# Will this change to a Trainium2 kernel pass its check?

The kernel runs 3 model parts in a row (granite350, mixerl, yuan) on the 8 cores of one Trainium2 chip. It is written with Tile and Bass and kept as a source tree under src/, which a build step joins into one file. The check builds it, runs it in the instruction-level simulator with the race detector on, and compares the outputs with a reference. The source before the change passes.

## The change

~~~diff
--- a/src/common/stream.py
+++ b/src/common/stream.py
@@ -21,11 +21,16 @@
                         eng.dma_start(out=out, in_=src).then_inc(sem, 16)
                     done.setdefault((sem, 16 * len(copies)), []).extend([tile[:], *(b[:] for b in (*behind, *sent))])
                     behind = sent = ()
+    def place(self, n):
+        name, shape, parts, slot = self.plan[n]
+        if name not in self.tiles:
+            self.tiles[name] = self.arena.place(name, shape, BF, SLOT * slot)
+        return self.tiles[name]
     def _upto(self, last):
         name = None
         while name != last:
             name, shape, parts, slot = self.plan[self.n]
-            tile = self.tiles[name] = self.arena.place(name, shape, BF, SLOT * slot)
+            tile = self.place(self.n)
             yield self.nc.sync, tile, self.sems[self.n % RINGS], [(part(tile), src) for src, part in parts]
             self.n += 1
 
--- a/src/granite350/attention.py
+++ b/src/granite350/attention.py
@@ -16,6 +16,7 @@
     st.vx_ready = keys.values(S, nc, k)
     for t in scores.ORDER:
         scores.unit(S, nc, k, 0, t)
+    project(S, nc, k)
     S.pe.wait(*st.ready[1][0])
     scores.rows(S, nc, k, 0)
     nothing = lambda: None
@@ -23,9 +24,9 @@
         u = [lambda t=t: scores.unit(S, nc, k, kv + 1, t) for t in scores.ORDER]
         rows = lambda: scores.rows(S, nc, k, kv + 1)
         between = [
-            [nothing, lambda: project(S, nc, k), u[0], u[1], lambda: (u[2](), u[3]()), rows],
-            [lambda: turn(S, nc, k), u[0], u[1], u[2], u[3], rows],
-            [u[0], u[1], u[2], u[3], rows, nothing],
+            [nothing, u[0], u[1], lambda: (u[2](), u[3]()), rows, nothing],
+            [nothing, lambda: turn(S, nc, k), u[0], u[1], lambda: (u[2](), u[3]()), rows],
+            [nothing, u[0], u[1], lambda: (u[2](), u[3]()), rows, nothing],
             [nothing, lambda: flip(S, nc, k, 0), nothing, nothing, nothing, nothing],
         ][kv]
         probs.head(S, nc, k, kv, between)
@@ -36,9 +37,9 @@
     S.leave(S.pool, m.qr, m.q2, m.rope_a, m.rope_b, k.cos, k.sin)
 def project(S, nc, k):
     st = k.attn
-    S.pe.wait(S.dve, st.max_done[3])
-    st.bank3, st.rotated = query.second(S, nc, k, 3)
-    st.ready[1].append(st.bank3)
+    emptied, st.rotated = query.second(S, nc, k, 5)
+    st.ready[1].append(emptied)
+    st.exp_done[-1] = emptied[1]
 def turn(S, nc, k):
     st = k.attn
     S.pe.wait(S.dve, st.max_done[7])
--- a/src/schedule.py
+++ b/src/schedule.py
@@ -95,9 +95,12 @@
             mixer_fold.run(S, nc, k)
             between(S, nc, k)
         fold(k, 4, 5)
+        k.stream.batch("m_down", behind=(m.xt, m.ht), sent=(m.hn,))
         with k.beats.section("mixer_tokens") as S:
             tokens.run(S, nc, k)
         ex.send(m.x2full[:].bitcast(I32), m.x2b[:].bitcast(I32), repeat="R p f -> S p R f")
+        with k.beats.section("yuan_pad") as S:
+            hidden.pad_weights(S, nc, k)
         fold(k, 5, 6)
         waiting(k, 6, 60)
         k.stream.batch("y_down2", behind=(m.x2full,), sent=(m.x2b,))
@@ -114,7 +117,7 @@
         with k.beats.section("mixer_second_down") as S:
             channels.second_down(S, nc, k)
         ex.send(flat(m.got[1]), flat(m.part[1], True), rearrange="R p (S f) -> S p R f")
-        waiting(k, 7, 24)
+        waiting(k, 7, 44)
         with k.beats.section("yuan_hidden") as S:
             yuan_norm.turn(S, nc, k)
             hidden.run(S, nc, k)
--- a/src/yuan/hidden.py
+++ b/src/yuan/hidden.py
@@ -8,28 +8,32 @@
     w = [k.stream.tiles[f"y_in{i}"] for i in range(8)]
     for mark in k.yT_ready:
         S.pe.wait(*mark)
-    def products(b):
+    def product(b, q):
         a, n = C.HID[b]
         if b >= 2:
             S.pe.wait(S.dve, k.hid_done[b - 2])
-        outs = [ar.bank(2 * (b % 2) + q)[0:n, 0:256] for q in range(2)]
-        marks.append([accumulate(S, nc, out, [(w[i][:, q, a : a + n], m.yT[:, i, :]) for i in range(8)]) for q, out in enumerate(outs)])
-    products(0)
-    products(1)
+        out = ar.bank(2 * (b % 2) + q)[0:n, 0:256]
+        marks.append(accumulate(S, nc, out, [(w[i][:, q, a : a + n], m.yT[:, i, :]) for i in range(8)]))
+    pad_units(S, nc, k)
+    S.dve.wait(S.pool, S.pool.n)
+    for b, q in ((0, 0), (0, 1), (1, 0)):
+        product(b, q)
     norm.factors(S, nc, k)
+    product(1, 1)
     S.dve.wait(S.act, k.rb_ready)
     for b, (a, n) in enumerate(C.HID):
         gate, up = (ar.bank(2 * (b % 2) + q)[0:n, 0:256] for q in range(2))
         tg, tu, sg = (x[b % 2][0:n, :] for x in (m.tg, m.tu, m.sg))
-        S.dve.wait(S.pe, marks[b][0])
+        S.dve.wait(S.pe, marks[2 * b])
         S.act.wait(S.dve, S.dve.mark(nc.vector.tensor_tensor(tg, gate, m.rb[0:n, :], op=ALU.mult)))
         s = S.act.mark(nc.scalar.activation(sg, tg, ACT.Silu))
-        S.dve.wait(S.pe, marks[b][1])
+        S.dve.wait(S.pe, marks[2 * b + 1])
         S.dve.settle(nc.vector.tensor_tensor(tu, up, m.rb[0:n, :], op=ALU.mult))
         S.dve.wait(S.act, s)
         k.hid_done.append(S.dve.mark(nc.vector.tensor_tensor(m.hid[0:n, b, :], tu, sg, op=ALU.mult)))
         if b + 2 < len(C.HID):
-            products(b + 2)
+            for q in range(2):
+                product(b + 2, q)
     S.leave(S.pe, m.yT, *w, *ar.pairs[0:2])
     S.leave(S.act, *m.sg, *m.tg)
     S.leave(S.dve, m.rb, m.hid, *m.tg, *m.tu, *m.sg, *ar.pairs[0:2])
@@ -42,7 +46,7 @@
             w = k.stream.tiles[f"y_down{b // 2}"]
             if t == 0:
                 S.pe.wait(S.dve, k.hid_done[b])
-            pairs.append((m.hid[0:n, b, 128 * t : 128 * t + 128], w[0:n, b % 2, 512 * q : 512 * q + 512]))
+            pairs.append((m.hid[:, b, 128 * t : 128 * t + 128], w[:, b % 2, 512 * q : 512 * q + 512]))
         p = accumulate(S, nc, bank, pairs)
         line, copy = ((S.act, nc.scalar.copy), (S.dve, nc.vector.tensor_copy))[q % 2]
         line.wait(S.pe, p)
@@ -51,4 +55,15 @@
     S.leave(S.pe, m.hid, *[k.stream.tiles[f"y_down{i}"] for i in range(3)], *pairs)
     S.leave(S.act, m.part[t], *pairs)
     S.leave(S.dve, m.part[t], *pairs)
+def pad_weights(S, nc, k):
+    w = k.stream.place(len(k.stream.plan) - 1)
+    _zeros(S, nc, w[:, 1, :])
+    S.leave(S.pool, w)
+def pad_units(S, nc, k):
+    _zeros(S, nc, k.y.hid[:, 5, :])
+    S.leave(S.pool, k.y.hid)
+def _zeros(S, nc, rows):
+    S.pool.wait(S.pool, S.pool.n)
+    for a, b in ((32, 64), (64, 128)):
+        S.pool.settle(nc.gpsimd.memset(rows[a:b], 0.0))
 
~~~

## Review

The diff adds Stream.place and calls it out of order for the last plan entry, from pad_weights in src/yuan/hidden.py. Which rings, semaphores and waits does src/common/stream.py use around the changed _upto, and how are behind and sent turned into ordering?

~~~text
$ cat -n src/common/stream.py | sed -n '1,60p'
1	from src.common.arena import SLOT, SLOTS
2	from src.common.types import BF
3	RINGS = 16
4	class Stream:
5	    def __init__(self, arena, tc):
6	        self.tc, self.nc, self.arena, self.n, self.batches = tc, tc.nc, arena, 0, 0
7	        self.sems = [tc.alloc_semaphore(f"ring{i}") for i in range(RINGS)]
8	        self.plan, self.tiles = [], {}
9	    def add(self, name, shape, parts, slot=None):
10	        self.plan.append((name, shape, parts, len(self.plan) % SLOTS if slot is None else slot))
11	    def batch(self, *items, behind=(), sent=()):
12	        self.batches += 1
13	        done = {}
14	        with self.tc.tile_critical(name=f"stream{self.batches}", done=done):
15	            if behind:
16	                self.nc.sync.keepalive_nop([self.nc.sync.lower_ap(b[:]) for b in behind])
17	                self.nc.sync.clobber_nop([self.nc.sync.lower_ap(b[:]) for b in sent])
18	            for item in items:
19	                for eng, tile, sem, copies in self._upto(item) if isinstance(item, str) else [item]:
20	                    for out, src in copies:
21	                        eng.dma_start(out=out, in_=src).then_inc(sem, 16)
22	                    done.setdefault((sem, 16 * len(copies)), []).extend([tile[:], *(b[:] for b in (*behind, *sent))])
23	                    behind = sent = ()
24	    def _upto(self, last):
25	        name = None
26	        while name != last:
27	            name, shape, parts, slot = self.plan[self.n]
28	            tile = self.tiles[name] = self.arena.place(name, shape, BF, SLOT * slot)
29	            yield self.nc.sync, tile, self.sems[self.n % RINGS], [(part(tile), src) for src, part in parts]
30	            self.n += 1
~~~

Stream.batch at lines 15-23 attaches behind and sent to the first streamed tile only, and line 29 picks the semaphore by plan index modulo 16. The diff moves m_down ahead of tokens in src/schedule.py. Which batches, sections and sends stand around the new lines there, and where did m_down stream before?

~~~text
$ cat -n src/schedule.py | sed -n '68,147p'
68	        ex.send(g.vall[:], g.v[:], repeat="R (j i) f -> S (R i) j f", sizes={"i": 16})
69	        with k.beats.section("granite_query") as S:
70	            query.first(S, nc, k)
71	        k.stream.batch("w_q1", "w_o1", gains[1], rows, *own, "y_in1", behind=(g.kall, g.vall), sent=(g.kr, g.v))
72	        with k.beats.section("granite_own") as S:
73	            attention.run(S, nc, k)
74	            mixout.run(S, nc, k)
75	            mlp.own(S, nc, k)
76	        ex.pair(g.xr[:], g.xo[:])
77	        k.stream.batch("y_in4", behind=(g.xr,), sent=(g.xo,))
78	        with k.beats.section("granite_other") as S:
79	            mlp.carry(k)
80	            S.act.wait(S.dve, c.turn_rows(S, nc, k.arena.bank(3)))
81	            mlp.hidden(S, nc, k, 1, lambda: yuan_fold.run(S, nc, k, (0, 1)))
82	            mlp.down(S, nc, k, lambda: yuan_fold.run(S, nc, k, (2, 3)))
83	        k.stream.batch("y_in5")
84	        ex.pair(g.got[:], g.part[:])
85	        with k.beats.section("granite_rest") as S:
86	            mlp.rest(S, nc, k)
87	        with k.beats.section("granite_output") as S:
88	            mlp.output(S, nc, k)
89	        early = slice(0, granite_config.EARLY)
90	        ex.send(m.xt[:], g.y0[early, :], rearrange="R (j i) (S f) -> S (R i) j f", sizes={"i": 16})
91	        with k.beats.section("mixer_hand") as S:
92	            hand.run(S, nc, k)
93	        ex.send(m.ht[:], m.hn[early, :], rearrange="R (j i) (S f) -> S (R i) j f", sizes={"i": 16})
94	        with k.beats.section("mixer_wait") as S:
95	            mixer_fold.run(S, nc, k)
96	            between(S, nc, k)
97	        fold(k, 4, 5)
98	        with k.beats.section("mixer_tokens") as S:
99	            tokens.run(S, nc, k)
100	        ex.send(m.x2full[:].bitcast(I32), m.x2b[:].bitcast(I32), repeat="R p f -> S p R f")
101	        fold(k, 5, 6)
102	        waiting(k, 6, 60)
103	        k.stream.batch("y_down2", behind=(m.x2full,), sent=(m.x2b,))
104	        with k.beats.section("mixer_channels") as S:
105	            channels.first(S, nc, k)
106	        ex.send(flat(m.got[0]), flat(m.part[0], True), rearrange="R p (S f) -> S p R f")
107	        with k.beats.section("mixer_second_up") as S:
108	            channels.second_up(S, nc, k)
109	        fold(k, 6, 8)
110	        waiting(k, 6, 40)
111	        with k.beats.section("mixer_output0") as S:
112	            output.run(S, nc, k, 0)
113	        ex.send(flat(m.y1[0]), m.y1o[0][:].rearrange("p j f -> p (j f)"), repeat="R p f -> S p R f")
114	        with k.beats.section("mixer_second_down") as S:
115	            channels.second_down(S, nc, k)
116	        ex.send(flat(m.got[1]), flat(m.part[1], True), rearrange="R p (S f) -> S p R f")
117	        waiting(k, 7, 24)
118	        with k.beats.section("yuan_hidden") as S:
119	            yuan_norm.turn(S, nc, k)
120	            hidden.run(S, nc, k)
121	            hidden.down(S, nc, k, 0)
122	        ex.gather(y.y0[:], g.y0[:])
123	        for t in range(2):
124	            nc.sync.dma_start(out=y.res[:, t, :], in_=m.y1[0][:, bass.ds((k.pid_sp % 4) * 2, 2), t, :])
125	        ex.send(y.got[0][:], y.part[0][:], rearrange="R p (S f) -> S p R f")
126	        with k.beats.section("mixer_output1") as S:
127	            output.run(S, nc, k, 1)
128	        ex.send(flat(m.y1[1]), m.y1o[1][:].rearrange("p j f -> p (j f)"), repeat="R p f -> S p R f")
129	        with k.beats.section("yuan_down1") as S:
130	            hidden.down(S, nc, k, 1)
131	        ex.send(y.got[1][:], y.part[1][:], rearrange="R p (S f) -> S p R f")
132	        for t in range(2):
133	            with k.beats.section(f"yuan_output{t}") as S:
134	                yuan_output.run(S, nc, k, t)
135	            ex.gather(y.y2[t][:], y.out[t][:])
136	        with tc.If(k.pid_sp == 0):
137	            store(nc, k, outs)
138	def between(S, nc, k):
139	    c = k.consts
140	    S.pool.mark(nc.gpsimd.tensor_copy(c.ident32[:], c.ident[:]))
141	    S.leave(S.pool, c.ident, c.ident32)
142	    warm.beat(S, nc, k, 6, 16)
143	def waiting(k, bank, count):
144	    with k.beats.section(f"warm{k.beats.k}") as S:
145	        warm.beat(S, k.nc, k, bank, count)
146	def fold(k, a, b):
147	    with k.beats.section(f"yuan_fold{a}") as S:
~~~

Lines 98-103 show that m_down had no batch of its own, so y_down2 carried it behind x2full. The changed pad section runs before that batch and takes the last plan entry. Where are the plan entries added, and with which slots?

~~~text
$ grep -rnE 'stream\.(add|batch|plan|tiles|place)|\badd\(|m_down|y_down|SLOTS?\b|HID\b|plan\.run' src
src/schedule.py:46:    mixer_plan.loads(k.stream, mw, "m_down")
src/schedule.py:64:        k.stream.batch(gains[0], front.own_rows(k, "x", g.x), "wkv", cos, sin, "w_q0")
src/schedule.py:71:        k.stream.batch("w_q1", "w_o1", gains[1], rows, *own, "y_in1", behind=(g.kall, g.vall), sent=(g.kr, g.v))
src/schedule.py:77:        k.stream.batch("y_in4", behind=(g.xr,), sent=(g.xo,))
src/schedule.py:83:        k.stream.batch("y_in5")
src/schedule.py:103:        k.stream.batch("y_down2", behind=(m.x2full,), sent=(m.x2b,))
src/common/arena.py:2:SLOT, SLOTS = 8192, 13
src/common/stream.py:1:from src.common.arena import SLOT, SLOTS
src/common/stream.py:9:    def add(self, name, shape, parts, slot=None):
src/common/stream.py:10:        self.plan.append((name, shape, parts, len(self.plan) % SLOTS if slot is None else slot))
src/common/stream.py:28:            tile = self.tiles[name] = self.arena.place(name, shape, BF, SLOT * slot)
src/granite350/query.py:13:    S.leave(S.pe, m.hT, m.qr, k.consts.ident, k.consts.zeros, ar.pairs[0], ar.pairs[2], ar.pairs[3], k.stream.tiles["w_q0"])
src/granite350/query.py:27:    wq = k.stream.tiles[f"w_q{n}"]
src/granite350/config.py:1:DIM, HID, KV, GROUPS, HEAD = 1024, 2048, 4, 4, 64
src/granite350/mlp.py:12:    S.leave(S.pe, m.xs, *[k.stream.tiles[f"{w}{h}"] for w in ("w_gate", "w_up") for h in range(2)], *ar.pairs)
src/granite350/mlp.py:24:            S.leave(S.pe, *[k.stream.tiles[f"{name}{h}"] for h in range(2)])
src/granite350/mlp.py:34:        w = k.stream.tiles[f"{name}{h}"]
src/granite350/mlp.py:66:        w = k.stream.tiles[f"w_down{f}"]
src/granite350/mlp.py:87:    S.leave(S.pe, m.xr, m.hidT, *m.hid, k.consts.ident, *[k.stream.tiles[f"w_down{h}"] for h in range(2)], *ar.pairs)
src/granite350/mlp.py:95:    S.leave(S.pe, m.hidT, *[k.stream.tiles[f"w_down{h}"] for h in range(2)], ar.pairs[2])
src/granite350/front.py:37:    wkv = k.stream.tiles["wkv"]
src/granite350/mixout.py:16:        wo = k.stream.tiles[f"w_o{kp}"]
src/granite350/mixout.py:20:    S.leave(S.pe, *[k.stream.tiles[f"w_o{n}"] for n in range(2)])
src/granite350/plan.py:49:    stream.add("wkv", [128, 2, 8, 256], kv)
src/granite350/plan.py:52:        stream.add(f"w_q{n}", [128, 8, 512], parts)
src/granite350/plan.py:55:        stream.add(f"w_o{kp}", [128, 4, 1024], [(wo[kp, kv], lambda t, kv=kv: t[64 * kv : 64 * kv + 64]) for kv in range(2)])
src/granite350/plan.py:58:            stream.add(f"{name}{h}", [128, 4, 1024], [(rows(name, h), lambda t: t[:])])
src/granite350/plan.py:61:        stream.add(f"w_down{f}", [128, 4, 1024], [(down[f], lambda t: t[:])])
src/granite350/attention.py:33:    S.leave(S.pe, m.hT, k.stream.tiles["w_q1"], m.kall, m.kT, m.qT, m.mrow, m.vx, m.qr, m.mixN, c.ident, c.mask, c.maskT, c.zeros, *m.p)
src/build.py:29:            out.add(n.name)
src/build.py:36:                out.add(n.id)
src/build.py:38:                out.add(n.name)
src/build.py:90:            top and self.strong.add(home)
src/build.py:96:                top and self.strong.add(home)
src/build.py:176:        seen.add(a)
src/build.py:182:        begun.add(name)
src/mixerl/tokens.py:7:    w = k.stream.tiles["m_tok"]
src/mixerl/config.py:1:DIM, TOK_HID, HID = 1024, 512, 4096
src/mixerl/plan.py:35:        "m_down": ([128, 4, 1024], [(w["w_c0down"].rearrange("(k p) n -> p k n", p=128), lambda t: t[:])]),
src/mixerl/plan.py:38:        stream.add(name, *every[name])
(58 lines in all)
~~~

The list stopped at 40 of 58 lines before src/yuan, so the y_down slots stay open; it did show 13 slots of 8192 bytes by plan index, and m_down at src/mixerl/plan.py:35. Which mixer buffers and stream items does that file place, and at which addresses?

~~~text
$ cat -n src/mixerl/plan.py | sed -n '1,60p'
1	from types import SimpleNamespace
2	from src.common.arena import RECV
3	from src.common.types import BF, F32
4	def tensors(ar):
5	    def at(cell, name, shape, dtype=BF, at=0, wide=False):
6	        return ar.cell(cell, "m_" + name, shape, dtype, at, wide)
7	    def recv(at, name, shape):
8	        return ar.place("m_" + name, shape, BF, RECV + at)
9	    return SimpleNamespace(
10	        hn=at("x", "hn", [128, 1024]),
11	        hj=[at("kT", f"hj{i}", [128, 1024], at=2048 * i) for i in range(3)],
12	        hT=at("qT", "hT", [128, 8, 384], wide=True),
13	        gc=at("vx", "gc", [128, 4, 384]),
14	        x2b=at("vx", "x2b", [128, 420], at=3072),
15	        part=[at("rope_a", "part0", [128, 8, 2, 128]), at("hT", "part1", [128, 8, 1, 128])],
16	        gt=at("mixT", "gt", [128, 4, 128]),
17	        x2=at("part", "x2", [128, 3, 128], F32),
18	        y1o=[at("kr", "y1o0", [128, 2, 128]), at("v", "y1o1", [128, 1, 128])],
19	        small=at("small2", "small", [128, 64], F32),
20	        b_up=at("small2", "b_up", [128, 4], F32, 256),
21	        xt=recv(8192, "xt", [128, 3, 128]),
22	        ht=recv(8960, "ht", [128, 3, 128]),
23	        x2full=recv(9728, "x2full", [128, 8, 420]),
24	        got=[recv(16448, "got0", [128, 8, 2, 128]), recv(20544, "got1", [128, 8, 1, 128])],
25	        y1=[recv(22592, "y1a", [128, 8, 2, 128]), recv(26688, "y1b", [128, 8, 1, 128])],
26	    )
27	def loads(stream, w, *names):
28	    tok = [
29	        (w["w_tu0"].rearrange("(k p) n -> p k n", p=128), lambda t: t[:, 0:1536].rearrange("p (k n) -> p k n", k=3)),
30	        (w["w_td0"].rearrange("(k p) n -> p k n", p=128), lambda t: t[:, 1536:3072].rearrange("p (k n) -> p k n", k=4)),
31	    ]
32	    every = {
33	        "m_tok": ([128, 3072], tok),
34	        "m_up": ([128, 8, 512], [(w["w_c0up"].rearrange("(p k) n -> p k n", p=128), lambda t: t[:])]),
35	        "m_down": ([128, 4, 1024], [(w["w_c0down"].rearrange("(k p) n -> p k n", p=128), lambda t: t[:])]),
36	    }
37	    for name in names:
38	        stream.add(name, *every[name])
~~~

The same list also left out which file in src/yuan adds y_down0 to y_down2; from pad_weights, stream.place reaches the last plan entry alone. What slots, shapes, parts and tile places does src/yuan/plan.py hold?

~~~text
$ grep -rnE . src/yuan/plan.py
1:from types import SimpleNamespace
2:from src.common.arena import RECV
3:from src.common.types import BF, F32
4:from src.yuan import config as C
5:def tensors(ar):
6:    def at(cell, name, shape, dtype=BF, at=0):
7:        return ar.cell(cell, "y_" + name, shape, dtype, at)
8:    def recv(at, name, shape):
9:        return ar.place("y_" + name, shape, BF, RECV + at)
10:    return SimpleNamespace(
11:        yT=at("rope_b", "yT", [128, 8, 256]),
12:        rt=at("qr", "rt", [128, 2, 128], F32),
13:        rb=at("qr", "rb", [128, 256], F32, 1024),
14:        junk=[at("xs", "junk0", [128, 1024]), at("xo", "junk1", [128, 1024])],
15:        hid=at("vx", "hid", [128, 6, 256]),
16:        tg=[at("mixT", f"tg{i}", [128, 256], F32, 1024 * i) for i in range(2)],
17:        tu=[at("mixN", f"tu{i}", [128, 256], F32, 1024 * i) for i in range(2)],
18:        sg=[at("x", f"sg{i}", [128, 256], F32, 1024 * i) for i in range(2)],
19:        part=[at("kT", f"part{i}", [128, 2048], at=4096 * i) for i in range(2)],
20:        res=at("hT", "res", [128, 2, 256]),
21:        out=[at("kr", "out0", [128, 256]), at("v", "out1", [128, 256])],
22:        small=at("small", "small", [128, 8], F32),
23:        got=[recv(28736 + 4096 * i, f"got{i}", [128, 8, 256]) for i in range(2)],
24:        y0=recv(36928, "y0all", [128, 7, 1024]),
25:        y2=[recv(4096 * i, f"y2all{i}", [128, 7, 256]) for i in range(2)],
26:    )
27:def loads_in(stream, w, blocks):
28:    for i in blocks:
29:        parts = []
30:        for half in range(2):
31:            for q, name in enumerate(("w_gate", "w_up")):
32:                row = C.HALF * half + 128 * i
33:                parts.append((w[name][row : row + 128, :], lambda t, n=2 * half + q: t[:, n, :]))
34:        stream.add(f"y_in{i}", [128, 4, C.OWN], parts)
35:def loads_down(stream, w):
36:    for i in range(3):
37:        parts = []
38:        for q in range(2):
39:            a, n = C.HID[2 * i + q]
40:            parts.append((w["w_down"][a : a + n, :], lambda t, q=q, n=n: t[0:n, q, :]))
(41 lines in all)
~~~

src/yuan/plan.py puts hid in cell vx at bytes 0 to 3072, where src/mixerl/plan.py:13 puts gc, and src/mixerl/plan.py:14 puts x2b at 3072. Its down loads write rows 0 to n. Line 46 of src/schedule.py loads m_down: in which order is the whole plan made, so which slot and semaphore do m_down and the last entry take?

~~~text
$ cat -n src/schedule.py | sed -n '28,67p'
28	    yw = {n.removeprefix("yuan_"): v for n, v in ins.items() if n.startswith("yuan_")}
29	    k.pid_sp, k.pid_pool = nc.sync.partition_id(), nc.gpsimd.partition_id()
30	    k.g, k.m, k.y = granite_plan.tensors(ar), mixer_plan.tensors(ar), yuan_plan.tensors(ar)
31	    region = Region(ar, CONST, RECV)
32	    k.consts = c = Consts(region, granite_config.BIG)
33	    k.cos, k.sin = region("cos", [128, 32], BF, 2), region("sin", [128, 32], BF, 2)
34	    k.g_t, k.b_t, k.b_dn = (region(n, [128, 128], BF, 2) for n in ("g_t", "b_t", "b_dn"))
35	    k.b_c16 = region("b_c16", [128, 8], BF, 2)
36	    k.rows = {"g_t": (k.g_t, mw["g_t0"]), "b_t": (k.b_t, mw["b_t0"]), "b_dn": (k.b_dn, mw["b_c0down"])}
37	    k.g_a, k.g_m = (c.gain(k.w[n], granite_plan.ORDER) for n in ("g_a", "g_m"))
38	    k.g_c, k.b_c = (c.gain(mw[n], "(p k) -> p k") for n in ("g_c0", "b_c0"))
39	    k.b_tu, k.b_td, k.b_up, k.g_y = (c.turned(v) for v in (mw["b_tu0"], mw["b_td0"], mw["b_c0up"], yw["g_m"]))
40	    k.ss1, k.r1, k.ss2, k.r2 = (k.g.small[:, i : i + 1] for i in range(4))
41	    k.stream = Stream(ar, tc)
42	    granite_plan.loads(k.stream, k.w)
43	    yuan_plan.loads_in(k.stream, yw, range(0, 2))
44	    mixer_plan.loads(k.stream, mw, "m_tok", "m_up")
45	    yuan_plan.loads_in(k.stream, yw, range(2, 6))
46	    mixer_plan.loads(k.stream, mw, "m_down")
47	    yuan_plan.loads_in(k.stream, yw, range(6, 8))
48	    yuan_plan.loads_down(k.stream, yw)
49	    k.beats = Beats(tc)
50	    k.sems = {n: tc.alloc_semaphore(f"in_{n}") for n in ("x", "cos", "sin", "gains", "late", "rows", *k.rows)}
51	    return k
52	def run(tc, ins, outs):
53	    nc = tc.nc
54	    with ExitStack() as stack:
55	        k = setup(tc, ins, stack)
56	        g, m, y, c = k.g, k.m, k.y, k.consts
57	        buffers = [g.kall, g.vall, g.xr, g.got, m.xt, m.ht, m.x2full, *m.got, *m.y1, *y.got, y.y0, *y.y2]
58	        stack.enter_context(tc.manual_schedule())
59	        ex = Exchange(tc, stack, buffers, 16)
60	        gains = [(eng, c.gains[i], k.sems[n], list(c.gain_loads(2 * i, 2 * i + 2))) for i, (eng, n) in enumerate(((nc.scalar, "gains"), (nc.sync, "late")))]
61	        rows = (nc.sync, c.raw, k.sems["rows"], list(c.row_loads()))
62	        own = [(nc.sync, tile, k.sems[n], [(tile[:], src[:].unsqueeze(0).broadcast_to((128, 128)))]) for n, (tile, src) in k.rows.items()]
63	        cos, sin = (front.own_rows(k, n, t) for n, t in (("cos", k.cos), ("sin", k.sin)))
64	        k.stream.batch(gains[0], front.own_rows(k, "x", g.x), "wkv", cos, sin, "w_q0")
65	        with k.beats.section("granite_front") as S:
66	            front.run(S, nc, k)
67	        ex.send(g.kall[:], g.kr[:], repeat="R (j i) f -> S (R i) j f", sizes={"i": 16})
~~~

Lines 42-48 give the order, so a default slot for the last entry would be that of an early y_in tile unless src/yuan/plan.py:41 sets one. Which slot do the down loads pass, and what row counts n do the blocks in C.HID have, given zeros only in block 5 from row 32?

~~~text
$ grep -rnE 'stream|HID|HALF|OWN|m\.hid|y\.hid|\.x2b|\.gc\b|hid_done' src/yuan
src/yuan/norm.py:19:    k.r_ready = norms.rsqrt(S, nc, m.small[:, 2:4], m.small[:, 0:2], 1 / C.HALF, C.EPS, c.half[:].broadcast_to((128, 2)))
src/yuan/config.py:1:DIM, HALF, OWN = 2048, 1024, 688
src/yuan/config.py:4:HID = [(128 * i, min(128, OWN - 128 * i)) for i in range(6)]
src/yuan/plan.py:27:def loads_in(stream, w, blocks):
src/yuan/plan.py:32:                row = C.HALF * half + 128 * i
src/yuan/plan.py:34:        stream.add(f"y_in{i}", [128, 4, C.OWN], parts)
src/yuan/plan.py:35:def loads_down(stream, w):
src/yuan/plan.py:39:            a, n = C.HID[2 * i + q]
src/yuan/plan.py:41:        stream.add(f"y_down{i}", [128, 2, C.DIM], parts, slot=0 if i == 2 else None)
src/yuan/fold.py:4:        w = k.stream.tiles[f"y_in{i}"]
src/yuan/hidden.py:7:    k.hid_done, marks = [], []
src/yuan/hidden.py:8:    w = [k.stream.tiles[f"y_in{i}"] for i in range(8)]
src/yuan/hidden.py:12:        a, n = C.HID[b]
src/yuan/hidden.py:14:            S.pe.wait(S.dve, k.hid_done[b - 2])
src/yuan/hidden.py:21:    for b, (a, n) in enumerate(C.HID):
src/yuan/hidden.py:30:        k.hid_done.append(S.dve.mark(nc.vector.tensor_tensor(m.hid[0:n, b, :], tu, sg, op=ALU.mult)))
src/yuan/hidden.py:31:        if b + 2 < len(C.HID):
src/yuan/hidden.py:35:    S.leave(S.dve, m.rb, m.hid, *m.tg, *m.tu, *m.sg, *ar.pairs[0:2])
src/yuan/hidden.py:41:        for b, (a, n) in enumerate(C.HID):
src/yuan/hidden.py:42:            w = k.stream.tiles[f"y_down{b // 2}"]
src/yuan/hidden.py:44:                S.pe.wait(S.dve, k.hid_done[b])
src/yuan/hidden.py:45:            pairs.append((m.hid[0:n, b, 128 * t : 128 * t + 128], w[0:n, b % 2, 512 * q : 512 * q + 512]))
src/yuan/hidden.py:51:    S.leave(S.pe, m.hid, *[k.stream.tiles[f"y_down{i}"] for i in range(3)], *pairs)
~~~

Line 41 puts y_down2 in slot 0, plan index 24, and OWN 688 leaves n = 688 - 640 = 48 in block 5, so zeroed rows 32 to 64 overlap written rows 32 to 48. The diff also sets exp_done[-1] from query.second. Who fills and awaits exp_done and the banks in src/granite350?

~~~text
$ grep -rnE 'exp_done|max_done|bank3|ready\[|\.ready\b|rotated|(ar|arena)\.bank\(|between|def (second|turn|flip|unit|rows|head)\b|return \(?S\.' src/granite350
src/granite350/query.py:16:def second(S, nc, k, bank):
src/granite350/query.py:19:    emptied = S.act.mark(nc.scalar.activation(m.q2[:], k.arena.bank(bank), ACT.Copy, scale=k.r1))
src/granite350/query.py:25:    return (S.act, emptied), (S.pool, S.pool.mark(combine(nc.gpsimd, k, 1)))
src/granite350/query.py:28:    return accumulate(S, nc, k.arena.bank(bank), [(k.g.hT[:, i, :], wq[:, i, :]) for i in range(8)])
src/granite350/query.py:31:    return rope.products(nc, k, k.arena.bank(bank), k.g.rope_a[:, half], k.g.rope_b[:, half])
src/granite350/query.py:35:def turn(S, nc, k, kv, bank, ready):
src/granite350/query.py:38:    bank = k.arena.bank(bank).bitcast(BF)
src/granite350/probs.py:9:def head(S, nc, k, kv, between):
src/granite350/probs.py:13:        between[i]()
src/granite350/probs.py:17:    between[-1]()
src/granite350/probs.py:23:    bank = k.arena.bank(4 + q % 2)
src/granite350/probs.py:24:    S.pe.wait(S.act, st.exp_done.get(q - 2, 0))
src/granite350/probs.py:31:    st.exp_done[q] = S.act.mark(nc.scalar.activation(m.p[q % 4][:], bank, ACT.Exp, scale=C.SCORE_SCALE))
src/granite350/probs.py:34:    return k.arena.bank(6 + kv % 2)[:, 0:260].rearrange("p (t e) -> p t e", t=4)
src/granite350/probs.py:40:    S.pe.wait(S.act, st.exp_done[q])
src/granite350/mlp.py:35:        S.pe.wait(S.dve, ready[h])
src/granite350/mlp.py:37:            out = k.arena.bank(4 * b + 2 * q + n)
src/granite350/mlp.py:44:    bank = k.arena.bank(4 * (f // 2) + f % 2)
src/granite350/mlp.py:51:    bank = k.arena.bank(4 * (f // 2) + 2 + f % 2)
src/granite350/mlp.py:52:    k.hid_ready[f] = S.dve.mark(nc.vector.scalar_tensor_tensor(m.hid[f % 2][:], bank, factor, m.sg[f % 2][:], op0=ALU.mult, op1=ALU.mult))
src/granite350/mlp.py:53:def flip(S, nc, k, f):
src/granite350/mlp.py:55:    out = k.arena.bank(f).bitcast(BF)
src/granite350/mlp.py:56:    S.pe.wait(S.dve, k.hid_ready[f])
src/granite350/mlp.py:62:    k.hidT_ready[f] = (line, line.mark(copy(m.hidT[:, f].rearrange("p k t -> p (k t)"), out[:, 0:512])))
src/granite350/mlp.py:67:        S.pe.wait(*k.hidT_ready[2 * b + f])
src/granite350/mlp.py:69:        mark = accumulate(S, nc, k.arena.bank(4 + 2 * b + n), pairs, first=f == 0, last=f == 1)
src/granite350/mlp.py:79:    S.dve.mark(nc.vector.scalar_tensor_tensor(m.x1[:, 0:512], ar.bank(4), C.RESIDUAL, m.x1[:, 0:512], op0=ALU.mult, op1=ALU.add))
src/granite350/mlp.py:84:            S.act.mark(nc.scalar.activation(m.part[:, half], ar.bank(6 + n), ACT.Copy, scale=C.RESIDUAL))
src/granite350/mlp.py:86:            S.dve.mark(nc.vector.tensor_scalar(m.part[:, half], ar.bank(6 + n), C.RESIDUAL, None, op0=ALU.mult))
src/granite350/mlp.py:94:    S.dve.mark(nc.vector.scalar_tensor_tensor(m.x1[:, 512:1024], ar.bank(5), C.RESIDUAL, m.x1[:, 512:1024], op0=ALU.mult, op1=ALU.add))
src/granite350/front.py:29:        out = ar.bank(h).bitcast(BF)
src/granite350/front.py:36:    c.turn_masks(S, nc, ar.bank(4), mask)
src/granite350/front.py:43:            t = accumulate(S, nc, ar.bank(2 + n)[:, 0:256], pairs, first=h == 0, last=h == 1)
src/granite350/front.py:48:    S.dve.settle(rope.products(nc, k, ar.bank(2)[:, 0:256], a, b))
src/granite350/front.py:52:    S.act.mark(nc.scalar.activation(m.v[:], ar.bank(3)[:, 0:256], ACT.Copy, scale=k.r1))
src/granite350/mixout.py:8:    S.pe.wait(S.act, st.exp_done[19])
src/granite350/mixout.py:14:        for mark in st.mix_ready[kp]:
src/granite350/mixout.py:18:            last = nc.tensor.matmul(ar.bank(4 + n), lhsT=m.mixT[:, kp, g, :], rhs=wo[:, g, 512 * n : 512 * n + 512], start=kp + g == 0, stop=kp == 1 and g == 3)
src/granite350/mixout.py:25:        rows.append(S.dve.mark(nc.vector.scalar_tensor_tensor(m.x1b[:, half], ar.bank(4 + n), C.RESIDUAL, m.x[:, half], op0=ALU.mult, op1=ALU.add)))
src/granite350/mixout.py:27:        out = ar.bank(6 + n).bitcast(BF)
(70 lines in all)
~~~

query.py:19 and 25 make emptied an ACT count, and probs.py:24 awaits exp_done.get(q - 2) on ACT for bank 4 + q % 2; other readers of bank 5 are still open. Line 19 is one; which engines read the bank in query.second, and does second itself make them wait?

~~~text
$ cat -n src/granite350/query.py | sed -n '1,48p'
1	from src.common import transpose, warm
2	from src.common.matmul import accumulate
3	from src.common.types import ACT, ALU, BF
4	from src.granite350 import rope
5	def first(S, nc, k):
6	    m, ar = k.g, k.arena
7	    S.dve.wait(S.pe, project(S, nc, k, 0, 0))
8	    warm.keep(S, nc, k, 5, 16)
9	    S.dve.settle(products(nc, k, 0, 0))
10	    ready = (S.dve, S.dve.mark(combine(nc.vector, k, 0)))
11	    for kv in range(2):
12	        turn(S, nc, k, kv, 6 + kv, ready)
13	    S.leave(S.pe, m.hT, m.qr, k.consts.ident, k.consts.zeros, ar.pairs[0], ar.pairs[2], ar.pairs[3], k.stream.tiles["w_q0"])
14	    S.leave(S.dve, m.rope_a, m.rope_b, m.qr, m.qT, m.small, k.cos, k.sin, ar.pairs[0], ar.pairs[3])
15	    S.leave(S.act, m.qT, ar.pairs[3])
16	def second(S, nc, k, bank):
17	    m = k.g
18	    S.act.wait(S.pe, project(S, nc, k, 1, bank))
19	    emptied = S.act.mark(nc.scalar.activation(m.q2[:], k.arena.bank(bank), ACT.Copy, scale=k.r1))
20	    S.pool.wait(S.act, emptied)
21	    q, half = m.q2[:].rearrange("p (h e) -> p h e", e=32), slice(512, 1024)
22	    for out, table in ((m.rope_a, k.cos), (m.rope_b, k.sin)):
23	        last = nc.gpsimd.tensor_tensor(out[:, half].rearrange("p (h e) -> p h e", e=32), q, table[:].unsqueeze(1).broadcast_to((128, 16, 32)), op=ALU.mult)
24	    S.pool.settle(last)
25	    return (S.act, emptied), (S.pool, S.pool.mark(combine(nc.gpsimd, k, 1)))
26	def project(S, nc, k, n, bank):
27	    wq = k.stream.tiles[f"w_q{n}"]
28	    return accumulate(S, nc, k.arena.bank(bank), [(k.g.hT[:, i, :], wq[:, i, :]) for i in range(8)])
29	def products(nc, k, n, bank):
30	    half = slice(512 * n, 512 * n + 512)
31	    return rope.products(nc, k, k.arena.bank(bank), k.g.rope_a[:, half], k.g.rope_b[:, half])
32	def combine(eng, k, n):
33	    half = slice(512 * n, 512 * n + 512)
34	    return rope.combine(eng, k.g.qr[:, half], k.g.rope_a[:, half], k.g.rope_b[:, half])
35	def turn(S, nc, k, kv, bank, ready):
36	    m, c = k.g, k.consts
37	    line, copy = ((S.act, nc.scalar.copy), (S.dve, nc.vector.tensor_copy))[kv % 2]
38	    bank = k.arena.bank(bank).bitcast(BF)
39	    S.pe.wait(*ready)
40	    srcs = [m.qr[:, 256 * kv + 64 * g : 256 * kv + 64 * g + 64] for g in range(4)]
41	    t = transpose.blocks(S, nc, c.ident, [bank[0:64, 128 * g : 128 * g + 128] for g in range(4)], srcs)
42	    line.wait(S.pe, t)
43	    src = bank[0:64, 0:512].rearrange("p (g j i) -> p g j i", g=4, i=16)
44	    return line, line.mark(copy(m.qT[0:64, kv].rearrange("p j g i -> p g j i"), src))
~~~

The diff puts pad_units into hidden.run, in yuan_hidden after yuan_norm.turn, on cell vx, where gc lies (src/mixerl/plan.py:13), after the section that src/schedule.py:114-115 names mixer_second_down. In src/mixerl/channels.py, which engines write and read gc, and which of them leave it?

~~~text
$ cat -n src/mixerl/channels.py | sed -n '1,60p'
1	from src.common import norms, transpose
2	from src.common.matmul import accumulate
3	from src.common.types import ACT, BF, F32
4	from src.mixerl import config as C
5	NORM_BANKS = (4, 5, 0)
6	def norm(S, nc, k, tiles):
7	    m, c, ar = k.m, k.consts, k.arena
8	    stats = {j: m.small[:, 16 * j : 16 * j + 16] for j in tiles}
9	    for j in tiles:
10	        last = nc.vector.bn_aggr(stats[j][:, 12:14], m.x2full[:, :, 384 + 12 * j : 396 + 12 * j].bitcast(F32))
11	    S.pool.wait(S.dve, S.dve.mark(last))
12	    var = m.small[:, 16 * tiles[0] : 16 * tiles[-1] + 16].rearrange("p (j s) -> p j s", s=16)[:, :, 13]
13	    S.dve.wait(S.pool, norms.rsqrt(S, nc, var, var, 1.0, C.EPS, c.half[:].broadcast_to((128, len(tiles)))))
14	    for j in tiles:
15	        h = S.dve.mark(norms.apply(nc, m.hj[j][:].rearrange("p (c f) -> p c f", c=8), m.x2full[:, :, 128 * j : 128 * j + 128], stats[j]))
16	        S.pe.wait(S.dve, h)
17	        out = ar.bank(NORM_BANKS[j]).bitcast(BF)
18	        cols = m.hj[j][:].rearrange("p (q i) -> p i q", i=8)
19	        t = transpose.blocks(S, nc, c.ident, [out[:, 128 * i : 128 * i + 128] for i in range(8)], [cols[:, i, :] for i in range(8)])
20	        line, copy = ((S.act, nc.scalar.copy), (S.dve, nc.vector.tensor_copy))[j > 0]
21	        line.wait(S.pe, t)
22	        k.hT_ready[j] = (line, line.mark(copy(m.hT[:, :, 128 * j : 128 * j + 128], out.rearrange("p (i t) -> p i t", i=8))))
23	def up(S, nc, k, group):
24	    m, ar = k.m, k.arena
25	    w = k.stream.tiles["m_up"]
26	    for j in group:
27	        S.pe.wait(*k.hT_ready[j])
28	    cols = slice(128 * group[0], 128 * group[-1] + 128)
29	    k.gelu_done = []
30	    for n in range(4):
31	        out = ar.bank(n)[:, 0 : 128 * len(group)]
32	        t = accumulate(S, nc, out, [(w[:, i, 128 * n : 128 * n + 128], m.hT[:, i, cols]) for i in range(8)])
33	        S.act.wait(S.pe, t)
34	        k.gelu_done.append(S.act.mark(nc.scalar.activation(m.gc[:, n, cols], out, ACT.Gelu_apprx_tanh, bias=m.b_up[:, n : n + 1])))
35	def down(S, nc, k, group, part):
36	    m, ar = k.m, k.arena
37	    w = k.stream.tiles["m_down"]
38	    for mark in k.gelu_done:
39	        S.pe.wait(S.act, mark)
40	    for i, j in enumerate(group):
41	        for n in range(2):
42	            out = ar.bank(4 + 2 * i + n)
43	            t = accumulate(S, nc, out, [(m.gc[:, q, 128 * j : 128 * j + 128], w[:, q, 512 * n : 512 * n + 512]) for q in range(4)])
44	            line, copy = ((S.act, nc.scalar.copy), (S.dve, nc.vector.tensor_copy))[n]
45	            line.wait(S.pe, t)
46	            line.mark(copy(part[:, 4 * n : 4 * n + 4, i, :], out.rearrange("p (c f) -> p c f", c=4)))
47	def first(S, nc, k):
48	    m, c, ar = k.m, k.consts, k.arena
49	    group = C.GROUPS[0]
50	    k.hT_ready = {}
51	    norm(S, nc, k, group)
52	    up(S, nc, k, group)
53	    S.pe.wait(S.act, k.gelu_done[0])
54	    norm(S, nc, k, C.GROUPS[1])
55	    down(S, nc, k, group, m.part[0])
56	    S.leave(S.pe, m.hT, m.gc, c.ident, k.stream.tiles["m_up"], k.stream.tiles["m_down"], *ar.pairs, *m.hj)
57	    S.leave(S.act, m.hT, m.gc, m.b_up, m.part[0], *ar.pairs)
58	    S.leave(S.dve, m.x2full, m.hT, m.small, m.part[0], *ar.pairs, *m.hj)
59	    S.leave(S.pool, m.small, c.half)
60	def second_up(S, nc, k):
~~~

The closing of hid's new Pool write and of y_down2's Pool write before its DMA both rest on how a section enters and leaves. Which lines in src/common/beats.py define section, leave, wait, settle and mark?

~~~text
$ grep -rnE 'def |done|tile_critical|wait_ge|lower_ap|nop\(|self\.n\b|then_inc|yield' src/common/beats.py
grep: src/common/beats.py: No such file or directory
~~~

The last lines did not show section or leave, since that file does not exist. query.py:18-25 showed ACT reading the bank, channels.py:34 and 43 ACT writing and PE reading gc. The diff moves project to bank 5 before the wait on st.ready[1][0]: which lines in src/granite350 use st.ready and st.max_done?

~~~text
$ grep -rnE 'st\.(ready|max_done)|k\.arena\.bank|def (unit|rows|values|turn|run)|bank\((t|4|5)|keys\.|ORDER =|bank3' src/granite350
src/granite350/query.py:19:    emptied = S.act.mark(nc.scalar.activation(m.q2[:], k.arena.bank(bank), ACT.Copy, scale=k.r1))
src/granite350/query.py:28:    return accumulate(S, nc, k.arena.bank(bank), [(k.g.hT[:, i, :], wq[:, i, :]) for i in range(8)])
src/granite350/query.py:31:    return rope.products(nc, k, k.arena.bank(bank), k.g.rope_a[:, half], k.g.rope_b[:, half])
src/granite350/query.py:35:def turn(S, nc, k, kv, bank, ready):
src/granite350/query.py:38:    bank = k.arena.bank(bank).bitcast(BF)
src/granite350/probs.py:23:    bank = k.arena.bank(4 + q % 2)
src/granite350/probs.py:34:    return k.arena.bank(6 + kv % 2)[:, 0:260].rearrange("p (t e) -> p t e", t=4)
src/granite350/mlp.py:37:            out = k.arena.bank(4 * b + 2 * q + n)
src/granite350/mlp.py:44:    bank = k.arena.bank(4 * (f // 2) + f % 2)
src/granite350/mlp.py:51:    bank = k.arena.bank(4 * (f // 2) + 2 + f % 2)
src/granite350/mlp.py:55:    out = k.arena.bank(f).bitcast(BF)
src/granite350/mlp.py:69:        mark = accumulate(S, nc, k.arena.bank(4 + 2 * b + n), pairs, first=f == 0, last=f == 1)
src/granite350/mlp.py:79:    S.dve.mark(nc.vector.scalar_tensor_tensor(m.x1[:, 0:512], ar.bank(4), C.RESIDUAL, m.x1[:, 0:512], op0=ALU.mult, op1=ALU.add))
src/granite350/mlp.py:94:    S.dve.mark(nc.vector.scalar_tensor_tensor(m.x1[:, 512:1024], ar.bank(5), C.RESIDUAL, m.x1[:, 512:1024], op0=ALU.mult, op1=ALU.add))
src/granite350/front.py:10:def run(S, nc, k):
src/granite350/front.py:36:    c.turn_masks(S, nc, ar.bank(4), mask)
src/granite350/mixout.py:6:def run(S, nc, k):
src/granite350/mixout.py:18:            last = nc.tensor.matmul(ar.bank(4 + n), lhsT=m.mixT[:, kp, g, :], rhs=wo[:, g, 512 * n : 512 * n + 512], start=kp + g == 0, stop=kp == 1 and g == 3)
src/granite350/mixout.py:25:        rows.append(S.dve.mark(nc.vector.scalar_tensor_tensor(m.x1b[:, half], ar.bank(4 + n), C.RESIDUAL, m.x[:, half], op0=ALU.mult, op1=ALU.add)))
src/granite350/mixout.py:39:        k.x1_ready = S.dve.mark(nc.vector.scalar_tensor_tensor(m.x1[:, half], ar.bank(4 + n), C.RESIDUAL, m.x[:, half], op0=ALU.mult, op1=ALU.add))
src/granite350/plan.py:4:ORDER = "(h p k) -> p h k"
src/granite350/plan.py:44:    def rows(name, h, cols=slice(0, 1024)):
src/granite350/attention.py:9:def run(S, nc, k):
src/granite350/attention.py:13:    for q, mark in enumerate(keys.turn(S, nc, k, 0, 4)):
src/granite350/attention.py:14:        st.ready[q] = [mark]
src/granite350/attention.py:16:    st.vx_ready = keys.values(S, nc, k)
src/granite350/attention.py:19:    S.pe.wait(*st.ready[1][0])
src/granite350/attention.py:39:    S.pe.wait(S.dve, st.max_done[3])
src/granite350/attention.py:40:    st.bank3, st.rotated = query.second(S, nc, k, 3)
src/granite350/attention.py:41:    st.ready[1].append(st.bank3)
src/granite350/attention.py:42:def turn(S, nc, k):
src/granite350/attention.py:44:    S.pe.wait(S.dve, st.max_done[7])
src/granite350/attention.py:45:    marks = keys.turn(S, nc, k, 1, 0)
src/granite350/attention.py:47:    st.ready[2] = st.ready[3] = marks
src/granite350/attention.py:50:    S.pe.wait(S.dve, st.max_done[15])
src/granite350/attention.py:54:        bank = k.arena.bank(2 * kp + half).bitcast(BF)
src/granite350/scores.py:2:ORDER = (3, 2, 1, 0)
src/granite350/scores.py:3:def unit(S, nc, k, kv, t):
src/granite350/scores.py:7:    S.pe.wait(S.dve, st.max_done.get(turn - 2, 0))
src/granite350/scores.py:8:    for mark in st.ready[kv]:
(47 lines in all)
~~~

attention.py:13 showed keys.turn taking bank argument 4 and giving ready[0] and ready[1]; those lines did not show whether keys.values or scores.unit uses bank 5, so that stays open. scores.py:7 awaits DVE max_done of two units earlier. Section entry in src/common also stays unread. Does the changed kernel pass with these two open?

## Verdict

1. The change zeroes tails for full-height matmuls, streams m_down earlier and moves project to bank 5.
2. hid shares cell vx with gc: hid is 6*256*2 = 3072 bytes, gc 4*384*2 = 3072, both from 0; x2b starts at 3072. gc is written at channels.py:34 and read at 43. pad_units runs in yuan_hidden, after mixer_second_down (schedule.py:114-120). That order is right, but Pool's wait likely rests on leave, whose code was not read.
3. Block 5 has n = 688 - 640 = 48, so Pool's rows 32-64 overlap DVE's rows 0-48. The new S.dve.wait on Pool orders them; PE waits for hid_done[b].
4. y_down2 uses slot 0. Its zeros also overlap the DMA's rows 32-48. yuan_pad precedes the batch, and leave likely holds the DMA back.
5. m_down keeps its plan position, so stream.py:29 gives it the same semaphore; its batch names xt and ht, sent before it.
6. Bank 5: ACT empties it (query.py:19), exp_done[-1] carries that ACT count, and probs.py:24 awaits it at q = 1.
7. Project now precedes the wait on ready[1][0], and keys.turn takes bank argument 4 (attention.py:13). scores.py:7 awaits DVE max_done of two units earlier. keys was not read, so this risk weighs most and stays open; it likely comes out ordered.

Forecast: passes.

## The check

~~~text
tile_stack_granite350_mixerl_yuan.py: 37 modules, 1323 lines
Relative error of output 0 in the simulator: 1.540e-03
Relative error of output 1 in the simulator: 3.784e-03
Relative error of output 2 in the simulator: 4.885e-03
1 passed
~~~

## What the pass rests on

The run passed, which leaves open how hid, gc and x2b share cell vx and what an early zeroing of hid would do. Line 1 of src/common/stream.py names src/common/arena.py: does it place a cell's tensors as separate Tile tiles over the same bytes?

~~~text
$ grep -rnE . src/common/arena.py
1:from src.common.types import F32, U8
2:SLOT, SLOTS = 8192, 13
3:RING, CONST, RECV, WORK = 0, 106496, 110592, 163328
4:END = 212832
5:CELLS = dict(
6:    x=2048, y0=2048, hT=2048, rope_a=4096, rope_b=4096, kr=512, v=512, qr=2048, vx=4160, kT=8192, qT=4096, p=4096,
7:    mixT=2048, mixN=2048, small=512, small2=512, xs=2080, xo=2080, part=2048,
8:)
9:class Arena:
10:    def __init__(self, nc, stack):
11:        self.nc = nc
12:        self.base = -(-nc.sbuf_base // 32) * 32
13:        stack.enter_context(nc.sbuf_tensor("arena", [128, END], U8))
14:        at, self.cells = WORK, {}
15:        for name, size in CELLS.items():
16:            self.cells[name] = (at, at + size)
17:            at += size
18:        assert at <= END, at
19:        self.pairs = [nc.alloc_psum_tensor(f"pair{i}", [128, 1024], F32) for i in range(4)]
20:    def place(self, name, shape, dtype, offset):
21:        return self.nc.alloc_sbuf_tensor_at(name, list(shape), dtype, offset=self.base + offset)
22:    def cell(self, cell, name, shape, dtype, at=0, wide=False):
23:        a, b = self.cells[cell]
24:        size = 4 if dtype == F32 else 2
25:        for d in shape[1:]:
26:            size *= d
27:        assert wide or a + at + size <= b, (name, at, size)
28:        return self.place(name, shape, dtype, a + at)
29:    def bank(self, i):
30:        return self.pairs[i // 2][:, 512 * (i % 2) : 512 * (i % 2) + 512]
31:class Region:
32:    def __init__(self, arena, start, end):
33:        self.arena, self.at, self.end = arena, start, end
34:    def __call__(self, name, shape, dtype, size):
35:        n = size
36:        for d in shape[1:]:
37:            n *= d
38:        t = self.arena.place(name, shape, dtype, self.at)
39:        self.at += -(-n // 32) * 32
40:        assert self.at <= self.end, (name, self.at, self.end)
(41 lines in all)
~~~

The section and leave code was left unread before the verdict. Both names occur in src/schedule.py as k.beats.section and S.leave. Which file and lines in src/common define section, leave, wait and settle?

~~~text
$ grep -rnE 'def (section|leave|wait|settle|mark|accumulate)\b|class |tile_critical|done' src/common
src/common/section.py:1:class Line:
src/common/section.py:4:    def mark(self, inst):
src/common/section.py:8:    def settle(self, inst):
src/common/section.py:11:    def wait(self, line, n):
src/common/section.py:15:class Section:
src/common/section.py:17:        self.tc, self.name, self.done = tc, name, {}
src/common/section.py:21:        self.body = self.tc.tile_critical(name=self.name, done=self.done)
src/common/section.py:27:                self.done.setdefault((line.sem, line.n), [])
src/common/section.py:29:    def leave(self, line, *tensors):
src/common/section.py:31:            self.done.setdefault((line.sem, line.n), []).extend(t[:] for t in tensors)
src/common/section.py:32:class Beats:
src/common/section.py:36:    def section(self, name):
src/common/arena.py:9:class Arena:
src/common/arena.py:31:class Region:
src/common/stream.py:4:class Stream:
src/common/stream.py:13:        done = {}
src/common/stream.py:14:        with self.tc.tile_critical(name=f"stream{self.batches}", done=done):
src/common/stream.py:22:                    done.setdefault((sem, 16 * len(copies)), []).extend([tile[:], *(b[:] for b in (*behind, *sent))])
src/common/consts.py:3:class Consts:
src/common/consts.py:56:        done = S.dve.settle(nc.vector.tensor_copy(self.cols[:, 32 : 32 + n], out))
src/common/consts.py:59:        return done
src/common/matmul.py:1:def accumulate(S, nc, out, pairs, first=True, last=True):
src/common/exchange.py:4:class Exchange:
~~~

Lines 20-28 of src/common/arena.py place tensors at fixed offsets, with cell vx 4160 bytes, so hid and gc share bytes with no slot handover there. Lines named in src/common/section.py define leave and wait: what happens at a wait for count 0, and can one line leave tensors at two counts?

~~~text
$ cat -n src/common/section.py | sed -n '1,41p'
1	class Line:
2	    def __init__(self, eng, sem):
3	        self.eng, self.sem, self.n, self.met = eng, sem, 0, {}
4	    def mark(self, inst):
5	        inst.then_inc(self.sem, 1)
6	        self.n += 1
7	        return self.n
8	    def settle(self, inst):
9	        self.wait(self, self.mark(inst))
10	        return self.n
11	    def wait(self, line, n):
12	        if n > self.met.get(line, 0):
13	            self.eng.wait_ge(line.sem, n)
14	            self.met[line] = n
15	class Section:
16	    def __init__(self, tc, sems, name):
17	        self.tc, self.name, self.done = tc, name, {}
18	        nc = tc.nc
19	        self.pe, self.act, self.dve, self.pool = (Line(e, s) for e, s in zip((nc.tensor, nc.scalar, nc.vector, nc.gpsimd), sems))
20	    def __enter__(self):
21	        self.body = self.tc.tile_critical(name=self.name, done=self.done)
22	        self.body.__enter__()
23	        return self
24	    def __exit__(self, *exc):
25	        for line in (self.pe, self.act, self.dve, self.pool):
26	            if line.n:
27	                self.done.setdefault((line.sem, line.n), [])
28	        return self.body.__exit__(*exc)
29	    def leave(self, line, *tensors):
30	        if line.n:
31	            self.done.setdefault((line.sem, line.n), []).extend(t[:] for t in tensors)
32	class Beats:
33	    def __init__(self, tc):
34	        self.tc, self.k = tc, 0
35	        self.sets = [[tc.alloc_semaphore(f"{e}{i}") for e in ("pe", "act", "dve", "pool")] for i in range(2)]
36	    def section(self, name):
37	        self.k += 1
38	        return Section(self.tc, self.sets[self.k % 2], name)
~~~

Offsets decide which gc writes cover hid's block 5: 5*256*2 = 2560 to 3072, inside gc row 3, which starts at 3*384*2 = 2304. In src/yuan/hidden.py as changed, where does pad_units stand, and which lines can move it to the yuan_pad section?

~~~text
$ cat -n src/yuan/hidden.py | sed -n '1,69p'
1	from src.common.matmul import accumulate
2	from src.common.types import ACT, ALU
3	from src.yuan import config as C
4	from src.yuan import norm
5	def run(S, nc, k):
6	    m, ar = k.y, k.arena
7	    k.hid_done, marks = [], []
8	    w = [k.stream.tiles[f"y_in{i}"] for i in range(8)]
9	    for mark in k.yT_ready:
10	        S.pe.wait(*mark)
11	    def product(b, q):
12	        a, n = C.HID[b]
13	        if b >= 2:
14	            S.pe.wait(S.dve, k.hid_done[b - 2])
15	        out = ar.bank(2 * (b % 2) + q)[0:n, 0:256]
16	        marks.append(accumulate(S, nc, out, [(w[i][:, q, a : a + n], m.yT[:, i, :]) for i in range(8)]))
17	    pad_units(S, nc, k)
18	    S.dve.wait(S.pool, S.pool.n)
19	    for b, q in ((0, 0), (0, 1), (1, 0)):
20	        product(b, q)
21	    norm.factors(S, nc, k)
22	    product(1, 1)
23	    S.dve.wait(S.act, k.rb_ready)
24	    for b, (a, n) in enumerate(C.HID):
25	        gate, up = (ar.bank(2 * (b % 2) + q)[0:n, 0:256] for q in range(2))
26	        tg, tu, sg = (x[b % 2][0:n, :] for x in (m.tg, m.tu, m.sg))
27	        S.dve.wait(S.pe, marks[2 * b])
28	        S.act.wait(S.dve, S.dve.mark(nc.vector.tensor_tensor(tg, gate, m.rb[0:n, :], op=ALU.mult)))
29	        s = S.act.mark(nc.scalar.activation(sg, tg, ACT.Silu))
30	        S.dve.wait(S.pe, marks[2 * b + 1])
31	        S.dve.settle(nc.vector.tensor_tensor(tu, up, m.rb[0:n, :], op=ALU.mult))
32	        S.dve.wait(S.act, s)
33	        k.hid_done.append(S.dve.mark(nc.vector.tensor_tensor(m.hid[0:n, b, :], tu, sg, op=ALU.mult)))
34	        if b + 2 < len(C.HID):
35	            for q in range(2):
36	                product(b + 2, q)
37	    S.leave(S.pe, m.yT, *w, *ar.pairs[0:2])
38	    S.leave(S.act, *m.sg, *m.tg)
39	    S.leave(S.dve, m.rb, m.hid, *m.tg, *m.tu, *m.sg, *ar.pairs[0:2])
40	def down(S, nc, k, t):
41	    m, ar = k.y, k.arena
42	    for q in range(4):
43	        bank = ar.bank(4 * (1 - t) + q)
44	        pairs = []
45	        for b, (a, n) in enumerate(C.HID):
46	            w = k.stream.tiles[f"y_down{b // 2}"]
47	            if t == 0:
48	                S.pe.wait(S.dve, k.hid_done[b])
49	            pairs.append((m.hid[:, b, 128 * t : 128 * t + 128], w[:, b % 2, 512 * q : 512 * q + 512]))
50	        p = accumulate(S, nc, bank, pairs)
51	        line, copy = ((S.act, nc.scalar.copy), (S.dve, nc.vector.tensor_copy))[q % 2]
52	        line.wait(S.pe, p)
53	        line.mark(copy(m.part[t][:, 512 * q : 512 * q + 512], bank))
54	    pairs = ar.pairs[2:4] if t == 0 else ar.pairs[0:2]
55	    S.leave(S.pe, m.hid, *[k.stream.tiles[f"y_down{i}"] for i in range(3)], *pairs)
56	    S.leave(S.act, m.part[t], *pairs)
57	    S.leave(S.dve, m.part[t], *pairs)
58	def pad_weights(S, nc, k):
59	    w = k.stream.place(len(k.stream.plan) - 1)
60	    _zeros(S, nc, w[:, 1, :])
61	    S.leave(S.pool, w)
62	def pad_units(S, nc, k):
63	    _zeros(S, nc, k.y.hid[:, 5, :])
64	    S.leave(S.pool, k.y.hid)
65	def _zeros(S, nc, rows):
66	    S.pool.wait(S.pool, S.pool.n)
67	    for a, b in ((32, 64), (64, 128)):
68	        S.pool.settle(nc.gpsimd.memset(rows[a:b], 0.0))
~~~

section.py:11-14 makes a wait for a met count empty, and line 29-31 lets one line leave tensors at two counts, so pad_units can follow pad_weights. hidden.py:17 zeroes hid in yuan_hidden, after the sections that write gc. Does zeroing hid in yuan_pad, before gc is written at channels.py:34, break the kernel?

The place of pad_units in yuan_hidden guards rows 48 to 128 of hid block 5. That block lies at bytes 2560 to 3072 of cell vx, within gc row 3 at bytes 2304 to 3072. Called from pad_weights in yuan_pad instead, the zeros come before the Gelu writes of gc at channels.py:34, which replace them. DVE later rewrites rows 0 to 48 alone in block 5, so the full-height matmul at hidden.py:49-50 should read bytes last written through m_gc on rows 48 to 128, and the read check should stop the run.

~~~diff
--- a/src/yuan/hidden.py
+++ b/src/yuan/hidden.py
@@ -14,7 +14,6 @@
             S.pe.wait(S.dve, k.hid_done[b - 2])
         out = ar.bank(2 * (b % 2) + q)[0:n, 0:256]
         marks.append(accumulate(S, nc, out, [(w[i][:, q, a : a + n], m.yT[:, i, :]) for i in range(8)]))
-    pad_units(S, nc, k)
     S.dve.wait(S.pool, S.pool.n)
     for b, q in ((0, 0), (0, 1), (1, 0)):
         product(b, q)
@@ -59,6 +58,7 @@
     w = k.stream.place(len(k.stream.plan) - 1)
     _zeros(S, nc, w[:, 1, :])
     S.leave(S.pool, w)
+    pad_units(S, nc, k)
 def pad_units(S, nc, k):
     _zeros(S, nc, k.y.hid[:, 5, :])
     S.leave(S.pool, k.y.hid)
~~~

Bad read: the build should succeed, and the simulator should stop at a matmul of hidden.down that reads y_hid, likely reported as potentially conflicting with m_gc.

~~~text
tile_stack_granite350_mixerl_yuan.py: 37 modules, 1323 lines
E   concourse.bass_interp.WorkerFailure: Worker process crashed during simulation: 1 (exit code 1), 2 (exit code 1), 3 (exit code 1), 4 (exit code 1), 5 (exit code 1), 6 (exit code 1), 7 (exit code 1), 8 (exit code 1)
E   Worker 1 raised RuntimeError: Attempt to read data for sbuf tensor timed_kernel/y_hid_161 (id: 70) accessed memory that's potentially conflicting with
E     - timed_kernel/m_gc_139 (debug: Some(OpDebugInfo(OpDebugInfoData { op_name: None, tensorizer_id: None, filename: Some("tile_stack_granite350_mixerl_yuan.py"), lineno: Some(30), bass_funcname: Some("common_arena__Arena.place"), kernel_name: Some("test_tile_stack_granite350_mixerl_yuan:timed_kernel"), 
E    [len(self.mem_ids) = 129]
E   caused by RuntimeError: in instruction I-2208: OpDebugInfo(OpDebugInfoData { op_name: None, tensorizer_id: None, filename: Some("tile_stack_granite350_mixerl_yuan.py"), lineno: Some(319), bass_funcname: Some("common_matmul__accumulate"), kernel_name: Some("test_tile_stack_granite350_mixerl_yuan:timed_kernel"), 
E   (The other workers' errors are in this exception's `raised`, and on stderr.)
1 failed
~~~

## Why

In src/yuan/plan.py and src/mixerl/plan.py, hid and gc both start at byte 0 of cell vx, so block 5 of hid (bytes 2560 to 3072) lies inside gc row 3. The changed kernel passes with pad_units in yuan_hidden, after the sections whose Gelu at channels.py:34 writes gc. With pad_units moved to yuan_pad, ahead of those writes, the run failed: a matmul of accumulate read y_hid where memory potentially conflicted with m_gc. The runs do not isolate the DVE wait on Pool, the order of y_down2's zeros and DMA, the earlier m_down batch, or the move to bank 5.

In these runs, matmul reads of hid held where the bytes read had been written through hid after gc's writes, and failed where zeros written before gc's writes were not rewritten.

Read before the verdict: src/common/stream.py:1-60, src/schedule.py:68-147, src/mixerl/plan.py:1-60, src/schedule.py:28-67, src/granite350/query.py:1-48, src/mixerl/channels.py:1-60.
